# Will this change to a Trainium2 kernel pass its check?

The kernel runs 3 model parts in a row (wavlm, owsm, tinymoe) on the 8 cores of one Trainium2 chip. It is written with Tile and Bass and kept as a source tree under src/, which a build step joins into one file. The check builds it, runs it in the instruction-level simulator with the race detector on, and compares the outputs with a reference. The source before the change passes.

## The change

~~~diff
--- a/src/common/conv.py
+++ b/src/common/conv.py
@@ -1,10 +1,12 @@
-from src.common.hw import ALU
+from src.common.hw import ACT, ALU
 from src.common.mm import mm
 def diagonals(cx, out, columns):
     for j, col in enumerate(columns):
-        cx.nc.vector.tensor_scalar(out[:, j, :], cx.consts.ident[:], col, None, ALU.mult)
         if j % 3 == 2:
+            cx.nc.scalar.activation(out[:, j, :], cx.consts.ident[:], ACT.Copy, scale=col)
             yield
+        else:
+            cx.nc.vector.tensor_scalar(out[:, j, :], cx.consts.ident[:], col, None, ALU.mult)
 def convolve(cx, ps, diag, shifted, start=True):
     taps = diag.shape[1]
     for j in range(taps):
--- a/src/common/norm.py
+++ b/src/common/norm.py
@@ -15,7 +15,7 @@
         self.plan, self.name = plan, name
     def get(self, part):
         return self.plan.fresh(self.name + part)
-def layer_norm(cx, tiles, z, order, count, out, bank, gain=None, bias=None):
+def layer_norm(cx, tiles, z, order, count, out, bank, gain=None, bias=None, parts=None):
     nc = cx.nc
     m, n = z.shape[1], z.shape[2]
     c, sq, r = tiles.get("_c"), tiles.get("_sq"), tiles.get("_r")
@@ -28,7 +28,10 @@
     column_sums(cx, ps[:, 0:n], [sq[:, t, :] for t in order])
     yield
     inverse_root(cx, r[:], ps[:, 0:n], count, cx.consts.eps[:, 0:1])
-    nc.vector.tensor_tensor(out if gain is None else c[:], c[:], over(r[:], m), ALU.mult)
+    dst = out if gain is None else c[:]
+    for first, end, done in parts or [(0, m, lambda: None)]:
+        nc.vector.tensor_tensor(dst[:, first:end, :], c[:, first:end, :], over(r[:], end - first), ALU.mult)
+        done()
     if gain is not None:
         for t in range(m):
             g, b = gain[:, t : t + 1], bias[:, t : t + 1]
--- a/src/owsm/cgmlp.py
+++ b/src/owsm/cgmlp.py
@@ -3,15 +3,19 @@
 from src.common.mm import mm, over
 from src.common.norm import centre, column_sums, inverse_root
 from src.owsm.config import MLP, PAD, SEEN, TOK
-from src.owsm.handover import seen
+from src.owsm.handover import PART, seen
 MINE = MLP // CORES
 def inputs(cx, t, banks):
-    for n, i in enumerate((2, 3, 0, 1)):
-        ps = cx.arena.bank(banks[n % len(banks)], "o_in")[:, 0:TOK]
-        for k in range(SEEN):
-            mm(cx, ps, t.win[:, k, i * P : (i + 1) * P], seen(t, k), start=k == 0, stop=k == SEEN - 1)
+    order = (2, 3, 0, 1)
+    ps = {i: cx.arena.bank(bank, "o_in")[:, 0:TOK] for i, bank in zip(order, banks)}
+    for half in range(2):
+        for i in order:
+            for k in range(PART * half, PART * (half + 1)):
+                mm(cx, ps[i], t.win[:, k, i * P : (i + 1) * P], seen(t, k), start=k == 0, stop=k == SEEN - 1)
+        yield
+    for i in order:
         out = t.val[:, i % 2, :] if i > 1 else t.gate[:, i, 1 : TOK + 1]
-        cx.nc.scalar.activation(out, ps, ACT.Gelu_apprx_tanh, bias=t.bias[:, i : i + 1], scale=1.0)
+        cx.nc.scalar.activation(out, ps[i], ACT.Gelu_apprx_tanh, bias=t.bias[:, i : i + 1], scale=1.0)
 def local_stats(cx, t, bank):
     nc = cx.nc
     sums = cx.arena.bank(bank, "o_vsum")[:, 0:TOK]
--- a/src/owsm/handover.py
+++ b/src/owsm/handover.py
@@ -1,5 +1,6 @@
 from src.common.norm import layer_norm
 from src.owsm.config import D, REPEAT, SEEN
+PART = SEEN // 2
 class Narrow:
     def __init__(self, tiles):
         self.tiles = tiles
@@ -7,9 +8,12 @@
         tile = self.tiles.get(part)
         return tile if part == "_r" else tile[:, 0:SEEN, :]
 def take_over(cx, t, y0T, bank):
-    yield from layer_norm(cx, Narrow(t.norm_x), y0T, REPEAT, D, t.xmine[:], bank)
-    out = t.xh[:].rearrange("p r f n -> p r (f n)")
-    cx.exchange.gather("o_x", out, t.xmine[:].rearrange("p f n -> p (f n)"), "R p f -> S p R f")
+    def send(half):
+        at = slice(PART * half, PART * (half + 1))
+        out = t.xh[:, :, at, :].rearrange("p r f n -> p r (f n)")
+        cx.exchange.gather(f"o_x{half}", out, t.xmine[:, at, :].rearrange("p f n -> p (f n)"), "R p f -> S p R f")
+    parts = [(PART * h, PART * (h + 1), lambda h=h: send(h)) for h in range(2)]
+    yield from layer_norm(cx, Narrow(t.norm_x), y0T, REPEAT, D, t.xmine[:], bank, parts=parts)
 def seen(t, k):
     return t.xh[:, :, k, :]
 
--- a/src/owsm/merge.py
+++ b/src/owsm/merge.py
@@ -13,8 +13,10 @@
 def attention_branch(cx, t, bank):
     return branch(cx, t, bank, t.bo_rows, tiles_of(t, WO, KT // 2), [t.mixes[:, r] for r in range(KT)], 0)
 def gated_branch(cx, t, bank):
-    inputs = [t.gateds[:, r, f] for r in range(KT) for f in range(2)]
-    return branch(cx, t, bank, t.bout_rows, tiles_of(t, WOUT, KT // 2), inputs, HALF)
+    order = [(r, f) for f in range(2) for r in range(KT)]
+    weights = tiles_of(t, WOUT, KT // 2)
+    inputs = [t.gateds[:, r, f] for r, f in order]
+    return branch(cx, t, bank, t.bout_rows, [weights[2 * r + f] for r, f in order], inputs, HALF)
 def smooth(cx, t, branch_no, bank):
     first = branch_no * HALF
     ps = cx.arena.bank(bank, "o_smooth")[:, 0 : HALF * 2 * OWN].rearrange("p (m u n) -> p m u n", m=HALF, u=2)
--- a/src/owsm/mlp.py
+++ b/src/owsm/mlp.py
@@ -34,5 +34,6 @@
 def store(cx, t):
     rows = cx.outs[1][:, :]
     cx.nc.sync.dma_start(out=rows[0:OWN], in_=t.y1[:])
-    cx.nc.sync.dma_start(out=rows[OWN:].rearrange("(c n) d -> c n d", n=OWN), in_=t.y1_all, cond=cx.pid < 1)
+    out = rows[OWN:].rearrange("(c n) d -> n c d", n=OWN)
+    cx.nc.sync.dma_start(out=out, in_=t.y1_all.rearrange("c n d -> n c d"), cond=cx.pid < 1)
 
--- a/src/owsm/windows.py
+++ b/src/owsm/windows.py
@@ -13,10 +13,9 @@
     fill((v, v, v), t.sendm[:], t.parts[:, 0, :])
     out, src = (x[:].rearrange("p r u n -> p r (u n)") for x in (t.mixes, t.sendm))
     cx.exchange.scatter("o_mix", out, src, "R p S f -> S p R f")
-def send_gated(cx, t):
+def send_gated(cx, t, f):
     v, a = cx.nc.vector.tensor_copy, cx.nc.scalar.copy
-    for f in range(2):
-        fill((v, v, v) if f else (a, v, v), t.sendg[:, :, f], t.parts[:, 1 + f, :])
-    out, src = (x[:].rearrange("p r f u n -> p r (f u n)") for x in (t.gateds, t.sendg))
-    cx.exchange.scatter("o_gated", out, src, "R p S f -> S p R f")
+    fill((a, v, v), t.sendg[:, :, f], t.parts[:, 1 + f, :])
+    out, src = (x[:, :, f].rearrange("p r u n -> p r (u n)") for x in (t.gateds, t.sendg))
+    cx.exchange.scatter(f"o_gated{f}", out, src, "R p S f -> S p R f")
 
--- a/src/schedule.py
+++ b/src/schedule.py
@@ -33,7 +33,7 @@
 from src.wavlm.plan import make_plan as w_plan
 ORDERED = {getattr(mybir.EngineType, e) for e in ("PE", "Activation", "DVE", "SP")}
 TRANSFERS = ["w_mix", "w_ffn1_x", "w_ffn1_y", "w_ffn0_x", "w_ffn0_y", "w_y1", "w_y0"]
-TRANSFERS += ["o_x", "o_stats", "o_mix", "o_gated", "o_merge", "o_ffn_x", "o_ffn_y", "o_y1", "t_x", "t_parts"]
+TRANSFERS += ["o_x0", "o_x1", "o_stats", "o_mix", "o_gated0", "o_gated1", "o_merge", "o_ffn_x", "o_ffn_y", "o_y1", "t_x", "t_parts"]
 def run(tc, ins, outs):
     with tc.manual_schedule(engines=ORDERED):
         cx = Ctx(tc, ins, outs)
@@ -70,8 +70,10 @@
     w.pack.turn(7)
     w_qkv.two_heads(cx, w)
     w_qkv.third_head(cx, w)
+    attention = w_attend.attend(cx, w)
+    step(attention)
     w_qkv.values(cx, w)
-    finish(w_attend.attend(cx, w))
+    finish(attention)
     w_attend.send_mix(cx, w)
     w_load.turn_own(cx, w)
     warm(cx, 7, 14)
@@ -87,6 +89,7 @@
     f1 = w_ffn.make_ffn(cx, w, 1, ((0, 5), (6, 7)), (4, 3))
     f1.give_tokens()
     finish(f1.ups(0), zero)
+    prepared = o_prep.prepare(cx, o, 3)
     use(cx, "gelu")
     f1.activate(0)
     f0 = w_ffn.make_ffn(cx, w, 0, ((1, 2), (6, 7)), (2, 3))
@@ -96,7 +99,7 @@
     step(ups)
     cx.stream.after(cx.last_mm)
     o_load.load_qkv(cx, o)
-    finish(ups)
+    finish(ups, prepared)
     f1.activate(1)
     use(cx, "exp")
     finish(f1.downs(1))
@@ -108,7 +111,6 @@
     cx.stream.after(cx.last_mm)
     o_load.load_branches(cx, o)
     t_load.load_past(cx, t, "keys")
-    finish(o_prep.prepare(cx, o, 5))
     weave(last, ups)
     weave(o_hand.take_over(cx, o, w.y0T[:, :, W_OWN + PART :], 0), ups)
     finish(ups)
@@ -124,36 +126,39 @@
     finish(f0.downs(0))
     f0.park(w.parked)
     finish(o_prep.fold_qkv(cx, o, 5))
-    o_cgmlp.inputs(cx, o, (6, 7))
+    finish(o_cgmlp.inputs(cx, o, (6, 7, 0, 1)))
     cx.stream.after(cx.last_mm)
     o_load.load_merge(cx, o)
     o_load.load_ffn(cx, o)
     use(cx, "exp")
-    o_attend.queries_keys(cx, o, (0, 1))
-    weave(o_cgmlp.local_stats(cx, o, 4), o_attend.values(cx, o, (3, 5)))
+    o_attend.queries_keys(cx, o, (2, 3))
+    weave(o_cgmlp.local_stats(cx, o, 4), o_attend.values(cx, o, (5, 6)))
     attention, norm = o_attend.attend(cx, o, 5), o_cgmlp.norm_values(cx, o, (6, 7))
     finish(attention)
     o_win.send_mix(cx, o)
     finish(norm)
-    finish(o_cgmlp.gate(cx, o, (6, 7)))
-    o_win.send_gated(cx, o)
-    keys = t_load.turn_keys(cx, t, (0, 1))
+    cx.stream.after(cx.last_mm)
+    t_load.load_past(cx, t, "vals")
+    gate = o_cgmlp.gate(cx, o, (6, 7))
+    for f in range(2):
+        step(gate)
+        o_win.send_gated(cx, o, f)
+    finish(o_merge.attention_branch(cx, o, 0))
+    o_merge.smooth(cx, o, 0, 1)
+    keys = t_load.turn_keys(cx, t, (4, 5))
     last = w_ffn.last_norm(cx, w, 0, f0, 3)
     weave(last, keys)
-    finish(w_finish.turn_back(cx, w, 1, 4), w_finish.turn_back(cx, w, 0, 5))
-    finish(keys)
-    finish(o_merge.attention_branch(cx, o, 0))
-    o_merge.smooth(cx, o, 0, 1)
     gated = o_merge.gated_branch(cx, o, 2)
     step(gated)
     cx.stream.after(cx.last_mm)
-    t_load.load_past(cx, t, "vals")
     t_load.load_weights(cx, t)
     t_load.load_out(cx, t)
     finish(gated)
     o_merge.smooth(cx, o, 1, 3)
     ready = t_load.prepare(cx, t, (0, 1))
-    weave(o_merge.merge(cx, o, own, (4, 5)), ready)
+    merge = o_merge.merge(cx, o, own, (4, 5))
+    step(merge)
+    finish(w_finish.turn_back(cx, w, 1, 6), w_finish.turn_back(cx, w, 0, 7), keys, merge)
     weave(o_mlp.norm(cx, o, 4), ready)
     use(cx, "silu")
     f = o_mlp.make_ffn(cx, o, ((2,), (3,)), (6, 7))
@@ -182,5 +187,5 @@
     t_finish.project_out(cx, t)
     warm(cx, 7, 12)
     o_mlp.store(cx, o)
-    t_finish.add_up(cx, t, o.y1[0:SEQ, :])
+    t_finish.add_up(cx, t, o.y1T[:, :, 0:SEQ])
 
--- a/src/tinymoe/finish.py
+++ b/src/tinymoe/finish.py
@@ -1,20 +1,28 @@
-from src.common.hw import ALU, P
-from src.common.mm import mm
-from src.tinymoe.config import D, SEQ
+from src.common.hw import BF, CORES, P
+from src.common.mm import add_tiles, mm, transpose_tiles
+from src.tinymoe.config import KT, SEEN, SEQ
 def project_out(cx, t):
-    for n in range(3):
-        at = slice(512 * n, 512 * (n + 1))
-        ps = cx.arena.bank(n, "t_out")[0:SEQ, :]
-        mm(cx, ps, t.mixT2[:], t.wo2[:, at], start=True)
-        mm(cx, ps, t.mixT1[:], t.wo1[:, at], stop=True)
-        (cx.nc.vector.tensor_copy if n % 2 else cx.nc.scalar.copy)(t.parts[0:SEQ, at], ps)
+    ps = cx.arena.bank(0, "t_out")[:, 0 : KT * SEQ].rearrange("p (m n) -> p m n", m=KT)
+    for m in range(KT):
+        at = slice(P * m, P * (m + 1))
+        mm(cx, ps[:, m], t.wo2[:, at], t.mixT2[:], start=m == 0)
+        mm(cx, ps[:, m], t.wo1[:, at], t.mixT1[:], stop=True)
+    cx.nc.vector.tensor_copy(t.parts[:, 0], ps)
     whole = t.parts[:]
-    cx.exchange.to_root("t_parts", whole, lambda r: whole[SEQ * r : SEQ * (r + 1), :], t.parts[0:SEQ, :])
+    cx.exchange.to_root("t_parts", whole, lambda r: whole[:, r], t.parts[:, 0])
 def add_up(cx, t, x):
-    for n in range(3):
-        at = slice(512 * n, 512 * (n + 1))
-        ps = cx.arena.bank(3 + n, "t_sum")[0:SEQ, :]
-        mm(cx, ps, t.sel[:], t.parts[:, at], start=True, stop=True)
-        cx.nc.vector.tensor_tensor(t.y2[:, at], ps, x[:, 512 * (n % 2) : 512 * (n % 2) + 512], ALU.add)
-        cx.nc.sync.dma_start(out=cx.outs[2][:, at], in_=t.y2[:, at])
+    nc = cx.nc
+    ps = cx.arena.bank(1, "t_sum")[:, 0 : KT * SEQ].rearrange("p (m n) -> p m n", m=KT)
+    for r in range(CORES):
+        mm(cx, ps, cx.consts.ident[:], t.parts[:, r], start=r == 0)
+    add_tiles(cx, ps[:, 0:SEEN], x)
+    add_tiles(cx, ps[:, SEEN:KT], x[:, 0 : KT - SEEN], stop=True)
+    nc.vector.tensor_copy(t.y2T[:], ps)
+    halves = KT // 2
+    for h in range(2):
+        rows = cx.arena.bank(2 + h, "t_y2_ps", BF)
+        transpose_tiles(cx, [rows[0:SEQ, i * P : (i + 1) * P] for i in range(halves)], [t.y2T[:, h * halves + i] for i in range(halves)])
+        at = slice(h * halves * P, (h + 1) * halves * P)
+        (nc.vector.tensor_copy if h else nc.scalar.copy)(t.y2[:, at], rows[0:SEQ, 0 : halves * P])
+        nc.sync.dma_start(out=cx.outs[2][:, at], in_=t.y2[:, at])
 
--- a/src/tinymoe/load.py
+++ b/src/tinymoe/load.py
@@ -33,7 +33,6 @@
     ident = cx.consts.ident[0:ROWS, 0:ROWS].rearrange("p (b g) -> p b g", g=GROUP)
     with nc.allow_low_precision("sums of zeros and a one"):
         nc.vector.tensor_reduce(t.mine[:, 0:SEQ], ident, AX.X, ALU.add)
-        nc.vector.tensor_reduce(t.sel[:], cx.consts.ident[:].rearrange("p (r b) -> p b r", b=SEQ), AX.X, ALU.add)
     nc.gpsimd.memset(t.qz[:], 0.0)
     yield
     gains = t.vec.all("g_a")
--- a/src/tinymoe/plan.py
+++ b/src/tinymoe/plan.py
@@ -15,7 +15,6 @@
         wo2=([P, D], BF),
         wo1=([HD, D], BF),
         qz=([P, PAIRS, ROWS], BF),
-        sel=([P, SEQ], BF),
         h=([P, SEEN, SEQ], BF),
         sq=([P, SEEN, SEQ], BF),
         r=([P, SEQ], F32),
@@ -31,9 +30,9 @@
         mixT1=([HD, SEQ], BF),
         mx=([ROWS, 2], F32),
     )
-    t.put(Book("own"), y2=([SEQ, D], BF))
+    t.put(Book("own"), y2=([SEQ, D], BF), y2T=([P, KT, SEQ], BF))
     book = Book("swap", swap_start)
-    t.put(book, hall=([P, CORES, SEEN, SEQ], BF), parts=([P, D], BF))
+    t.put(book, hall=([P, CORES, SEEN, SEQ], BF), parts=([P, CORES, KT, SEQ], BF))
     book = cx.const_book
     t.put(book, cos=([SEQ, 4, HALF], F32), sin=([SEQ, 4, HALF], F32), turn=([SEQ, 2, HALF], BF), mine=([ROWS, P], BF))
     t.__dict__["vec"] = Pack(cx, book, "tvec", 12)
--- a/src/wavlm/finish.py
+++ b/src/wavlm/finish.py
@@ -16,6 +16,7 @@
     q.dma_start(out=head[0:PART], in_=t.y0[0:PART, b, :])
     q.dma_start(out=tail[0:TAIL], in_=t.y0[PART:OWN, b, :])
     root = cx.pid < 1
-    q.dma_start(out=head[PART:].rearrange("(c n) d -> c n d", n=PART), in_=t.y0_all[b][:, 0:PART, :], cond=root)
-    q.dma_start(out=tail[TAIL:].rearrange("(c n) d -> c n d", n=TAIL), in_=t.y0_all[b][:, PART:OWN, :], cond=root)
+    for out, n, at in ((head[PART:], PART, slice(0, PART)), (tail[TAIL:], TAIL, slice(PART, OWN))):
+        src = t.y0_all[b][:, at, :].rearrange("c n d -> n c d")
+        q.dma_start(out=out.rearrange("(c n) d -> n c d", n=n), in_=src, cond=root)
 
--- a/src/wavlm/qkv.py
+++ b/src/wavlm/qkv.py
@@ -14,6 +14,8 @@
     return ps
 def two_heads(cx, t):
     pack = t.pack
+    for s, w in enumerate((t.wq, t.wk)):
+        cx.nc.vector.tensor_copy(t.wqk2[:, :, 64 * s : 64 * s + 64], w[:, :, P:W])
     ps = contract(cx, t, 4, "w_q01", t.wq)
     put_queries(cx, t.q0[0:64], ps[0:64], pack.col("b_q")[0:64])
     put_queries(cx, t.q1[64:128], ps[64:128], pack.col("b_q")[64:128])
@@ -21,14 +23,12 @@
     cx.nc.scalar.activation(t.k01[:], ps[:], ACT.Identity, bias=pack.col("b_k"), scale=1.0)
 def third_head(cx, t):
     pack = t.pack
-    for s, w in enumerate((t.wq, t.wk)):
-        cx.nc.vector.tensor_copy(t.wqk2[:, :, 64 * s : 64 * s + 64], w[:, :, P:W])
     ps = contract(cx, t, 6, "w_qk2", t.wqk2)
     put_queries(cx, t.q2[0:64], ps[0:64], pack.col("b_q", 1)[0:64])
     cx.nc.scalar.activation(t.k2[0:64], ps[64:128, :], ACT.Identity, bias=pack.col("b_k", 1)[0:64], scale=1.0)
 def values(cx, t):
     for i in range(QT):
-        ps = cx.arena.bank(7, "w_v")
+        ps = cx.arena.bank(6 + i % 2, "w_v")
         for k in range(KT):
             mm(cx, ps[:, 0:W], t.xT[:, k, i * P : (i + 1) * P], t.wv[:, k, :], start=k == 0)
         mm(cx, ps[:, 0:W], cx.consts.ones[:], t.bv[:], stop=True)
~~~

## Review

The change splits transfers o_x and o_gated in halves, reorders schedule.py and alters tile shapes in tinymoe. Which files does the source tree hold, so that the memory plan and the arena can be found?

~~~text
$ wc -l src/*
    1 src/NAME
  206 src/build.py
   61 src/common/arena.py
   60 src/common/attention.py
   16 src/common/consts.py
   11 src/common/conv.py
   15 src/common/ctx.py
   44 src/common/exchange.py
   12 src/common/hw.py
   28 src/common/mm.py
   39 src/common/norm.py
   32 src/common/pack.py
   66 src/common/pair_ffn.py
   19 src/common/routes.py
   28 src/common/stream.py
    7 src/common/tables.py
    9 src/common/toeplitz.py
   23 src/common/weave.py
    8 src/main.py
   55 src/owsm/attend.py
   53 src/owsm/cgmlp.py
   33 src/owsm/config.py
   14 src/owsm/handover.py
   66 src/owsm/load.py
   37 src/owsm/merge.py
   37 src/owsm/mlp.py
   94 src/owsm/plan.py
   47 src/owsm/prepare.py
   21 src/owsm/windows.py
  185 src/schedule.py
   38 src/tinymoe/attend.py
   20 src/tinymoe/config.py
   19 src/tinymoe/finish.py
   53 src/tinymoe/load.py
   40 src/tinymoe/plan.py
   43 src/tinymoe/qkv.py
   61 src/wavlm/attend.py
   23 src/wavlm/config.py
   33 src/wavlm/ffn.py
   20 src/wavlm/finish.py
   65 src/wavlm/load.py
   19 src/wavlm/out_proj.py
   83 src/wavlm/plan.py
   35 src/wavlm/qkv.py
 1879 total
~~~

The listing shows 44 files, 43 of them Python, with src/common/arena.py at 61 lines. Hazards to settle: banks shared by reordered phases, and the altered tile shapes in tinymoe. What order, banks and weaves does src/schedule.py set in lines 81 to 160?

~~~text
$ cat -n src/schedule.py | sed -n '81,160p'
81	    one, zero = w_out.out_proj(cx, w, 1, 3, 4), w_out.out_proj(cx, w, 0, 1, 2)
82	    step(one, 3)
83	    step(zero)
84	    step(one)
85	    step(zero)
86	    finish(one)
87	    f1 = w_ffn.make_ffn(cx, w, 1, ((0, 5), (6, 7)), (4, 3))
88	    f1.give_tokens()
89	    finish(f1.ups(0), zero)
90	    use(cx, "gelu")
91	    f1.activate(0)
92	    f0 = w_ffn.make_ffn(cx, w, 0, ((1, 2), (6, 7)), (2, 3))
93	    f0.give_tokens()
94	    ups = f1.ups(1)
95	    finish(f0.ups(0))
96	    step(ups)
97	    cx.stream.after(cx.last_mm)
98	    o_load.load_qkv(cx, o)
99	    finish(ups)
100	    f1.activate(1)
101	    use(cx, "exp")
102	    finish(f1.downs(1))
103	    f1.give_sums()
104	    finish(f1.downs(0))
105	    ups = f0.ups(1)
106	    last = w_ffn.last_norm(cx, w, 1, f1, 0)
107	    step(last)
108	    cx.stream.after(cx.last_mm)
109	    o_load.load_branches(cx, o)
110	    t_load.load_past(cx, t, "keys")
111	    finish(o_prep.prepare(cx, o, 5))
112	    weave(last, ups)
113	    weave(o_hand.take_over(cx, o, w.y0T[:, :, W_OWN + PART :], 0), ups)
114	    finish(ups)
115	    return f0
116	def owsm(cx, w, o, t, f0):
117	    own = w.y0T[:, :, W_OWN + PART :]
118	    use(cx, "gelu")
119	    f0.activate(0)
120	    f0.activate(1)
121	    finish(o_prep.fold_inputs(cx, o, 4))
122	    finish(f0.downs(1))
123	    f0.give_sums()
124	    finish(f0.downs(0))
125	    f0.park(w.parked)
126	    finish(o_prep.fold_qkv(cx, o, 5))
127	    o_cgmlp.inputs(cx, o, (6, 7))
128	    cx.stream.after(cx.last_mm)
129	    o_load.load_merge(cx, o)
130	    o_load.load_ffn(cx, o)
131	    use(cx, "exp")
132	    o_attend.queries_keys(cx, o, (0, 1))
133	    weave(o_cgmlp.local_stats(cx, o, 4), o_attend.values(cx, o, (3, 5)))
134	    attention, norm = o_attend.attend(cx, o, 5), o_cgmlp.norm_values(cx, o, (6, 7))
135	    finish(attention)
136	    o_win.send_mix(cx, o)
137	    finish(norm)
138	    finish(o_cgmlp.gate(cx, o, (6, 7)))
139	    o_win.send_gated(cx, o)
140	    keys = t_load.turn_keys(cx, t, (0, 1))
141	    last = w_ffn.last_norm(cx, w, 0, f0, 3)
142	    weave(last, keys)
143	    finish(w_finish.turn_back(cx, w, 1, 4), w_finish.turn_back(cx, w, 0, 5))
144	    finish(keys)
145	    finish(o_merge.attention_branch(cx, o, 0))
146	    o_merge.smooth(cx, o, 0, 1)
147	    gated = o_merge.gated_branch(cx, o, 2)
148	    step(gated)
149	    cx.stream.after(cx.last_mm)
150	    t_load.load_past(cx, t, "vals")
151	    t_load.load_weights(cx, t)
152	    t_load.load_out(cx, t)
153	    finish(gated)
154	    o_merge.smooth(cx, o, 1, 3)
155	    ready = t_load.prepare(cx, t, (0, 1))
156	    weave(o_merge.merge(cx, o, own, (4, 5)), ready)
157	    weave(o_mlp.norm(cx, o, 4), ready)
158	    use(cx, "silu")
159	    f = o_mlp.make_ffn(cx, o, ((2,), (3,)), (6, 7))
160	    f.give_tokens()
~~~

In lines 140 to 156 turn_keys used banks (0, 1) and finish(keys) stood ahead of merge; the change runs turn_keys in banks (4, 5) beside merge in (4, 5). How does src/common/arena.py turn books into addresses, and banks into slots with waits?

~~~text
$ cat -n src/common/arena.py | sed -n '1,61p'
1	from contextlib import ExitStack
2	from dataclasses import dataclass
3	from concourse import bass
4	from src.common.hw import BANK, F32, P, size_of
5	KB = 1024
6	SIZES = {
7	    "const": 9.5,
8	    "swap": 24.25,
9	    "attn": 54,
10	    "ffn": 37,
11	    "work": 22,
12	    "mid": 46,
13	    "own": 15.25,
14	}
15	REGIONS, _at = {}, 0
16	for _name, _kb in SIZES.items():
17	    REGIONS[_name] = (int(_at * KB), int(_kb * KB))
18	    _at += _kb
19	class Book:
20	    def __init__(self, region, start=0):
21	        self.base, self.size = REGIONS[region]
22	        self.at, self.region = start, region
23	    def take(self, shape, dtype):
24	        n = size_of(dtype)
25	        for d in shape[1:]:
26	            n *= d
27	        n = -(-n // 32) * 32
28	        here = self.at
29	        self.at += n
30	        assert self.at <= self.size, f"region {self.region}: {self.at} of {self.size} bytes"
31	        return self.base + here
32	@dataclass
33	class Slot:
34	    offset: int
35	    shape: tuple
36	    dtype: object
37	class Arena:
38	    def __init__(self, tc):
39	        self.tc, self.stack = tc, ExitStack()
40	        self.sbuf = self.stack.enter_context(tc.tile_pool(name="arena", bufs=1))
41	        self.psum = self.stack.enter_context(tc.tile_pool(name="banks", bufs=1, space=bass.MemoryType.PSUM))
42	    def tile(self, slot, name):
43	        return self.sbuf.tile(list(slot.shape), slot.dtype, name=name, offset=slot.offset)
44	    def bank(self, i, name, dtype=F32, banks=1):
45	        cols = banks * BANK // size_of(dtype)
46	        return self.psum.tile([P, cols], dtype, name=name, offset=i * BANK)
47	    def close(self):
48	        self.stack.close()
49	class Plan:
50	    def __init__(self, arena, prefix):
51	        self.__dict__.update(arena=arena, prefix=prefix, slots={})
52	    def put(self, book, **tiles):
53	        for name, (shape, dtype) in tiles.items():
54	            self.slots[name] = Slot(book.take(shape, dtype), shape, dtype)
55	    def fresh(self, name):
56	        return self.arena.tile(self.slots[name], self.prefix + name)
57	    def __getattr__(self, name):
58	        if name not in self.slots:
59	            raise AttributeError(name)
60	        self.__dict__[name] = self.fresh(name)
61	        return self.__dict__[name]
~~~

src/common/arena.py places a tile at the region base plus the running offset and makes it at first use. The offsets of tiles in the plan files depend on the constants of the config files, which have not been shown. Which values do KT and SEQ take in src?

~~~text
$ grep -rnE '^[A-Z][A-Z0-9_, ]* = ' src
src/tinymoe/config.py:1:D, SEQ, PAST, HD, GROUP = 1536, 16, 512, 64, 3
src/tinymoe/config.py:2:KT = D // 128
src/tinymoe/config.py:3:SEEN = 8
src/tinymoe/config.py:4:REPEAT = list(range(8)) + list(range(4))
src/tinymoe/config.py:5:QW = GROUP * HD
src/tinymoe/config.py:6:W = QW + 2 * HD
src/tinymoe/config.py:7:ROWS = SEQ * GROUP
src/tinymoe/config.py:8:PAIRS = SEQ // 2
src/tinymoe/config.py:9:ST = PAST // 128
src/tinymoe/config.py:10:HALF = HD // 2
src/tinymoe/config.py:11:SCALE = 0.125
src/tinymoe/config.py:12:EIGHT = ("core_a", "core_b", "hbm")
src/tinymoe/config.py:13:SHARDS = {
src/wavlm/config.py:1:D, HID, TOK, BLOCK = 768, 3072, 1024, 512
src/wavlm/config.py:2:KT, HT = D // 128, HID // 256
src/wavlm/config.py:3:HEADS, HD = 3, 64
src/wavlm/config.py:4:W = HEADS * HD
src/wavlm/config.py:5:QT = BLOCK // 128
src/wavlm/config.py:6:PART = 16
src/wavlm/config.py:7:OWN = QT * PART
src/wavlm/config.py:8:TAIL = OWN - PART
src/wavlm/config.py:9:SPAN = BLOCK + 2 * PART
src/wavlm/config.py:10:SCALE = 0.125
src/wavlm/config.py:11:J4 = ("core_b", "hbm")
src/wavlm/config.py:12:SHARDS = {
src/wavlm/plan.py:6:UP = [f"up{i}" for i in range(KT // 2)]
src/wavlm/plan.py:7:DOWN = [f"down{i}" for i in range(HT // 4)]
src/schedule.py:34:ORDERED = {getattr(mybir.EngineType, e) for e in ("PE", "Activation", "DVE", "SP")}
src/schedule.py:35:TRANSFERS = ["w_mix", "w_ffn1_x", "w_ffn1_y", "w_ffn0_x", "w_ffn0_y", "w_y1", "w_y0"]
src/common/arena.py:5:KB = 1024
src/common/arena.py:6:SIZES = {
src/common/stream.py:2:RING = 14
src/common/stream.py:3:WAIT = mybir.DependencyInfo(mybir.DependencyClass.Sync, mybir.DependencyReason.DATA)
src/common/tables.py:1:SETS = {
src/common/routes.py:4:ARMS = 128
src/common/toeplitz.py:2:QUARTER = 32
src/common/attention.py:5:AHEAD = 3
src/common/exchange.py:5:POOL = [mybir.EngineType.Pool]
src/common/hw.py:2:BF = mybir.dt.bfloat16
src/common/hw.py:3:F32 = mybir.dt.float32
(73 lines in all)
~~~

The new parts tile keeps 8*12*16*2 = 3072 bytes, equal to 1536*2. The shared banks remain. What does src/tinymoe/load.py do in turn_keys, and which banks and tiles are used?

~~~text
$ cat -n src/tinymoe/load.py | sed -n '1,53p'
1	from src.common.hw import ALU, AX, BF, P
2	from src.common.mm import transpose_tiles
3	from src.tinymoe.config import GROUP, HALF, HD, KT, PAIRS, PAST, QW, ROWS, SCALE, SEEN, SEQ, ST
4	def load_vectors(cx, t):
5	    t.vec.add("g_a", cx.ins["tinymoe_g_a"][:])
6	    loads = list(t.vec.loads)
7	    for i, key in enumerate(("cos", "sin")):
8	        loads.append((t.turn[:, i, :], cx.ins["tinymoe_" + key][:, :].to_broadcast([SEQ, HALF])))
9	    cx.stream.load([t.vec.tiles.rows[:], t.turn[:]], loads)
10	def load_past(cx, t, name):
11	    past = cx.ins[f"tinymoe_{name[0]}_past"][:, :, :, :].rearrange("b o (p s) e -> p (b o) (s e)", p=P)
12	    tile = getattr(t, name)
13	    flat = tile[:].rearrange("p b s e -> p b (s e)")
14	    cx.stream.load([tile[:]], [(flat[:, b : b + 4, :], past[:, b : b + 4, :]) for b in range(0, SEQ, 4)])
15	def load_weights(cx, t):
16	    pairs, at = [], 0
17	    for key, n in (("q", QW), ("k", HD), ("v", HD)):
18	        w = cx.ins["tinymoe_w_" + key][:, :].rearrange("(k p) n -> p k n", p=P)
19	        pairs += [(t.w[:, k : k + 6, at : at + n], w[:, k : k + 6, :]) for k in (0, 6)]
20	        at += n
21	    cx.stream.load([t.w[:]], pairs)
22	def load_out(cx, t):
23	    wo = cx.ins["tinymoe_w_o"]
24	    cx.stream.load([t.wo2[:], t.wo1[:]], [(t.wo2[:], wo[0:P, :]), (t.wo1[:], wo[P:QW, :])])
25	def prepare(cx, t, banks):
26	    nc = cx.nc
27	    t.vec.turn(banks[0])
28	    for i, tile in enumerate((t.cos, t.sin)):
29	        for j in range(4):
30	            nc.vector.tensor_scalar(tile[:, j, :], t.turn[:, i, :], SCALE if j < GROUP else 1.0, None, ALU.mult)
31	    yield
32	    nc.gpsimd.memset(t.mine[:], 0.0)
33	    ident = cx.consts.ident[0:ROWS, 0:ROWS].rearrange("p (b g) -> p b g", g=GROUP)
34	    with nc.allow_low_precision("sums of zeros and a one"):
35	        nc.vector.tensor_reduce(t.mine[:, 0:SEQ], ident, AX.X, ALU.add)
36	        nc.vector.tensor_reduce(t.sel[:], cx.consts.ident[:].rearrange("p (r b) -> p b r", b=SEQ), AX.X, ALU.add)
37	    nc.gpsimd.memset(t.qz[:], 0.0)
38	    yield
39	    gains = t.vec.all("g_a")
40	    for k in range(KT):
41	        nc.vector.tensor_scalar(t.w[:, k, :], t.w[:, k, :], gains[:, k : k + 1], None, ALU.mult)
42	        if k % 4 == 3:
43	            yield
44	    nc.vector.tensor_tensor(t.w[:, 0:4, :], t.w[:, 0:4, :], t.w[:, SEEN:KT, :], ALU.add)
45	    yield
46	def turn_keys(cx, t, banks):
47	    for p in range(PAIRS):
48	        ps = cx.arena.bank(banks[p % 2], "t_keysT_ps", BF)
49	        for half in range(2):
50	            out = ps[64 * half : 64 * half + 64]
51	            transpose_tiles(cx, [out[:, s * P : (s + 1) * P] for s in range(ST)], [t.keys[:, 2 * p + half, s, :] for s in range(ST)])
52	        (cx.nc.vector.tensor_copy if p % 2 else cx.nc.scalar.copy)(t.keysT[:, p, 0:PAST], ps[:, 0:PAST])
53	        yield
~~~

turn_keys is a generator, and its stepping is decided elsewhere. What do step, finish, weave and warm in src/common/weave.py do with a generator that has further yields?

~~~text
$ cat -n src/common/weave.py | sed -n '1,23p'
1	from src.common.hw import P
2	from src.common.mm import mm
3	def step(stage, chunks=1):
4	    for _ in range(chunks):
5	        next(stage, None)
6	def finish(*stages):
7	    for stage in stages:
8	        for _ in stage:
9	            pass
10	def weave(main, *fillers):
11	    queue = list(fillers)
12	    for _ in main:
13	        while queue:
14	            try:
15	                next(queue[0])
16	                break
17	            except StopIteration:
18	                queue.pop(0)
19	def warm(cx, bank, n):
20	    ps = cx.arena.bank(bank, "warm")
21	    z = cx.consts.zeros
22	    for _ in range(n):
23	        mm(cx, ps[:], z[:, 0:P], z[:], start=True, stop=True)
~~~

turn_keys reuses banks 4 and 5 after step(merge), which was also given 4 and 5. Does merge in src/owsm/merge.py hold either bank across its first yield?

~~~text
$ cat -n src/owsm/merge.py | sed -n '1,37p'
1	from src.common.conv import convolve
2	from src.common.hw import P
3	from src.common.mm import add_tiles, bias_rows, mm, project, run
4	from src.owsm.config import HALF, KT, OWN, WIDE
5	from src.owsm.plan import MERGE, WO, WOUT
6	def tiles_of(t, names, per):
7	    return [getattr(t, n)[:, k, :] for n in names for k in range(per)]
8	def branch(cx, t, bank, rows, weights, inputs, first):
9	    ps = cx.arena.bank(bank, "o_branch")[:, 0 : HALF * 2 * WIDE].rearrange("p (m u n) -> p m u n", m=HALF, u=2)
10	    mm(cx, ps, rows[:], t.edge[:], start=True)
11	    yield from project(cx, ps, weights, inputs, HALF, each=16)
12	    cx.nc.scalar.copy(t.pair[:, first : first + HALF], ps)
13	def attention_branch(cx, t, bank):
14	    return branch(cx, t, bank, t.bo_rows, tiles_of(t, WO, KT // 2), [t.mixes[:, r] for r in range(KT)], 0)
15	def gated_branch(cx, t, bank):
16	    inputs = [t.gateds[:, r, f] for r in range(KT) for f in range(2)]
17	    return branch(cx, t, bank, t.bout_rows, tiles_of(t, WOUT, KT // 2), inputs, HALF)
18	def smooth(cx, t, branch_no, bank):
19	    first = branch_no * HALF
20	    ps = cx.arena.bank(bank, "o_smooth")[:, 0 : HALF * 2 * OWN].rearrange("p (m u n) -> p m u n", m=HALF, u=2)
21	    for i in range(HALF):
22	        convolve(cx, ps[:, i], t.mdiag[:, first + i], lambda j: t.pair[:, first + i, :, j : j + OWN], start=i == 0)
23	    cx.nc.vector.tensor_copy(t.m[:, first : first + HALF], ps)
24	def merge(cx, t, xown, banks):
25	    weights = tiles_of(t, MERGE, HALF)
26	    ps = cx.arena.bank(banks[0], "o_merge")[:, 0 : KT * OWN].rearrange("p (m n) -> p m n", m=KT)
27	    run(project(cx, ps, weights, [t.m[:, k, 1, :] for k in range(KT)], KT, first=True))
28	    cx.nc.vector.tensor_copy(t.part[:], ps)
29	    cx.exchange.swap("o_merge", t.back[:], t.part[:])
30	    ps = cx.arena.bank(banks[1], "o_merge")[:, 0 : KT * OWN].rearrange("p (m n) -> p m n", m=KT)
31	    bias_rows(cx, ps, t.mb_rows, 0, KT, OWN)
32	    add_tiles(cx, ps[:, 0:6, :], xown)
33	    add_tiles(cx, ps[:, 6:8, :], xown[:, 0:2, :])
34	    run(project(cx, ps, weights, [t.m[:, k, 0, :] for k in range(KT)], KT, last=False))
35	    yield
36	    add_tiles(cx, ps, t.back[:], stop=True)
37	    cx.nc.scalar.copy(t.x2[:], ps)
~~~

merge allocates bank 5 at src/owsm/merge.py line 30 and still uses it after its yield at lines 36 and 37. How many times do last_norm in src/wavlm/ffn.py and its layer norm yield, so that the number of turn_keys steps taken before the merge can be counted?

~~~text
$ cat -n src/wavlm/ffn.py | sed -n '1,33p'
1	from src.common.hw import ACT
2	from src.common.norm import layer_norm
3	from src.common.pair_ffn import PairFfn
4	from src.wavlm.config import D, HT, KT, OWN
5	from src.wavlm.plan import DOWN, UP
6	def make_ffn(cx, t, b, up_banks, down_banks):
7	    get = lambda name: getattr(t, f"{name}{b}")
8	    return PairFfn(
9	        cx,
10	        name=f"w_ffn{b}",
11	        x=get("x")[:],
12	        residual=get("x")[:],
13	        peer=get("peer"),
14	        hid=get("hid"),
15	        part=get("part"),
16	        back=get("back"),
17	        up=[getattr(t, UP[k // 2])[:, k % 2, :] for k in range(KT)],
18	        down=[getattr(t, DOWN[k // 4])[:, k % 4, :] for k in range(HT)],
19	        up_rows=t.bup_rows,
20	        down_rows=t.bdown_rows,
21	        act=ACT.Gelu_apprx_tanh,
22	        up_banks=up_banks,
23	        down_banks=down_banks,
24	        copy=cx.nc.vector.tensor_copy,
25	    )
26	def last_norm(cx, t, b, f, norm_bank):
27	    post = getattr(t, f"post{b}")
28	    if f.parked is None:
29	        cx.nc.scalar.copy(post[:], f.finish())
30	    else:
31	        f.finish_parked(post[:])
32	    out = t.y0T[:, :, b * OWN : (b + 1) * OWN]
33	    yield from layer_norm(cx, getattr(t, f"norm{b}"), post[:], range(KT), D, out, norm_bank, t.pack.all("g_m"), t.pack.all("b_m"))
~~~

The yields of the wrapper last_norm come from the common norm. How many yields has layer_norm in src/common/norm.py?

~~~text
$ cat -n src/common/norm.py | sed -n '1,39p'
1	from src.common.hw import ACT, ALU, BF, F32, P
2	from src.common.mm import mm, over
3	def column_sums(cx, out, tiles):
4	    for i, t in enumerate(tiles):
5	        mm(cx, out, cx.consts.ones[:], t, start=i == 0, stop=i == len(tiles) - 1)
6	def centre(cx, out, z, sums, count):
7	    m = z.shape[1]
8	    cx.nc.vector.scalar_tensor_tensor(out, over(sums, m), -1.0 / count, z, ALU.mult, ALU.add)
9	def inverse_root(cx, out, sums, count, eps):
10	    cx.nc.scalar.activation(out, sums, ACT.Ln, bias=eps, scale=1.0 / count)
11	    cx.nc.scalar.activation(out, out, ACT.Exp, scale=-0.5)
12	class NormTiles:
13	    def __init__(self, plan, book, name, m, n):
14	        plan.put(book, **{name + "_c": ([P, m, n], BF), name + "_sq": ([P, m, n], BF), name + "_r": ([P, n], F32)})
15	        self.plan, self.name = plan, name
16	    def get(self, part):
17	        return self.plan.fresh(self.name + part)
18	def layer_norm(cx, tiles, z, order, count, out, bank, gain=None, bias=None):
19	    nc = cx.nc
20	    m, n = z.shape[1], z.shape[2]
21	    c, sq, r = tiles.get("_c"), tiles.get("_sq"), tiles.get("_r")
22	    ps = cx.arena.bank(bank, "ln_sums")
23	    column_sums(cx, ps[:, 0:n], [z[:, t, :] for t in order])
24	    yield
25	    centre(cx, c[:], z, ps[:, 0:n], count)
26	    nc.vector.tensor_tensor(sq[:], c[:], c[:], ALU.mult)
27	    ps = cx.arena.bank(bank, "ln_vars")
28	    column_sums(cx, ps[:, 0:n], [sq[:, t, :] for t in order])
29	    yield
30	    inverse_root(cx, r[:], ps[:, 0:n], count, cx.consts.eps[:, 0:1])
31	    nc.vector.tensor_tensor(out if gain is None else c[:], c[:], over(r[:], m), ALU.mult)
32	    if gain is not None:
33	        for t in range(m):
34	            g, b = gain[:, t : t + 1], bias[:, t : t + 1]
35	            if t % 2:
36	                nc.scalar.activation(out[:, t, :], c[:, t, :], ACT.Identity, bias=b, scale=g)
37	            else:
38	                nc.vector.tensor_scalar(out[:, t, :], c[:, t, :], g, b, ALU.mult, ALU.add)
39	    yield
~~~

layer_norm yields three times, so weave runs turn_keys for p 0, 1, 2; p 3, 5, 7 then take bank 5 before merge resumes. What do the pages say of a tile whose place is allocated again while uses remain?

~~~text
$ grep -rnE '(deadlock|released?|overlap|stale|slot).*(tile|alloc|pool|offset|use|access)' docs
(library or docs, not printed)
~~~

docs/trainium-docs/programming-models/02-tile.md line 48 says that the first write into a tile placed with offset= is held back until older tiles written in the same place have been used for the last time, and line 246 that a release depends on every accessor. What do lines 44 to 68 say of a read of the earlier tile afterwards?

~~~text
$ cat -n docs/trainium-docs/programming-models/02-tile.md | sed -n '44,68p'
(library or docs, not printed)
~~~

Lines 48 and 62 of 02-tile.md showed that the first write of a tile placed with offset= waits for the last use of the earlier tile in its place, and that one instruction which reads a tile and writes a second one in the same place ends the compile in a deadlock. Do transpose_tiles and add_tiles in src/common/mm.py both issue on PE, whose order schedule.py line 34 fixes?

~~~text
$ cat -n src/common/mm.py | sed -n '1,28p'
1	from src.common.hw import P
2	def mm(cx, out, lhsT, rhs, start=False, stop=False):
3	    cx.last_mm = cx.nc.tensor.matmul(out, lhsT, rhs, start=start, stop=stop, skip_group_check=True)
4	def spread(ap, n):
5	    p, m = ap.shape
6	    return ap.unsqueeze(2).to_broadcast([p, m, n])
7	def over(ap, m):
8	    p, n = ap.shape
9	    return ap.unsqueeze(1).to_broadcast([p, m, n])
10	def bias_rows(cx, out, rows, first, count, n):
11	    total = rows.shape[0]
12	    sel = cx.consts.ident[0:total, first : first + count]
13	    mm(cx, out, rows[0:total, :], spread(sel, n), start=True)
14	def add_tiles(cx, out, tiles, stop=False):
15	    mm(cx, out, cx.consts.ident[:], tiles, stop=stop)
16	def project(cx, out, weights, inputs, m_tiles, first=False, last=True, each=None):
17	    n, done = len(weights), 0
18	    for k in range(n):
19	        for m in range(m_tiles):
20	            mm(cx, out[:, m], weights[k][:, m * P : (m + 1) * P], inputs[k], start=first and not done, stop=last and k == n - 1)
21	            done += 1
22	            if each and done % each == 0:
23	                yield
24	def run(stage):
25	    for _ in stage:
26	        pass
27	def transpose_tiles(cx, out, tiles):
28	    return [cx.nc.tensor.transpose(o, t, cx.consts.ident[0 : t.shape[0], 0 : t.shape[0]]) for o, t in zip(out, tiles)][0]
~~~

src/common/mm.py lines 3, 15 and 28 put the add_tiles of merge and the transposes of turn_keys on nc.tensor. The bank 5 cycle rests on lines that were read; a refusal of the split broadcasts or of Copy with a column scale stays open. Does the check stop on that cycle of waits?

## Verdict

1. The change splits o_x and o_gated, moves o_prep.prepare, the vals load and the attention branch, and runs turn_keys in banks (4, 5) beside merge in (4, 5).
2. Before, turn_keys used (0, 1) and finish(keys) stood ahead of merge (schedule.py 140-156).
3. Now weave(last, keys) takes three steps, because layer_norm yields three times (norm.py 24, 29, 39). PAIRS is 16 // 2 = 8, so p = 3 to 7 remain.
4. step(merge) allocates bank 5 at merge.py 30, fills it and yields at 35; lines 36 and 37 still use it. The new finish runs keys before merge, and p = 3 takes banks[1] = 5 (tinymoe/load.py 48).
5. 02-tile.md line 48: the first write waits for the last use of the earlier tile. The transposes of p = 3 (mm.py 28) wait for add_tiles and the copy of merge, but add_tiles (mm.py 15) stands behind them on PE, whose order is fixed (schedule.py 34). That is a cycle.
6. Closed: parts keeps 8*12*16*2 = 3072 bytes, equal to 1536*2 (tinymoe/config.py 1-2).
7. Open, weighed lower: limits on the split broadcasts, Copy with a column scale, banks of owsm attention, values and turn_back, and the add_up lifetimes.

Forecast: deadlock.

## The check

~~~text
tile_stack_wavlm_owsm_tinymoe.py: 42 modules, 1743 lines
E   concourse.bass_interp.DeadlockException: Deadlock detected!
E   Tile t_keysT_ps_3934 (needed by I-3935, InstMatmult from src/common/mm.py:28) is waiting for a slot of tag 'offset=10240 bytes=2048 bufs=1 align_bytes=32' of pool 'banks' (bufs=1); all of that tag's slots are held by o_merge_3591.
E   If the tiles on a line above must be live at the same time, raise bufs= for their tag or give some of them another tag.
E   If tiles on the same bytes must be live at the same time, give one of them other bytes, for example with offset= or a larger ring window.
Core 0 deadlocked waiting for tile slot t_keysT_ps_3934 (space=PSUM, bytes=262144, tag=Some("offset=10240 bytes=2048 bufs=1 align_bytes=32_banks_100")) in I-3935
(cores stuck: [0]; every core's waits and its program are in check.log)
1 failed
~~~

## Finding the cause

The build stopped at t_keysT_ps waiting for a bank at offset 10240, which is 5*2048, held by o_merge, as traced. One cure would be to give turn_keys banks that nothing holds. Where does the changed src/schedule.py use banks 0 and 1 around turn_keys, and where does ready first run?

~~~text
$ cat -n src/schedule.py | sed -n '118,191p'
118	def owsm(cx, w, o, t, f0):
119	    own = w.y0T[:, :, W_OWN + PART :]
120	    use(cx, "gelu")
121	    f0.activate(0)
122	    f0.activate(1)
123	    finish(o_prep.fold_inputs(cx, o, 4))
124	    finish(f0.downs(1))
125	    f0.give_sums()
126	    finish(f0.downs(0))
127	    f0.park(w.parked)
128	    finish(o_prep.fold_qkv(cx, o, 5))
129	    finish(o_cgmlp.inputs(cx, o, (6, 7, 0, 1)))
130	    cx.stream.after(cx.last_mm)
131	    o_load.load_merge(cx, o)
132	    o_load.load_ffn(cx, o)
133	    use(cx, "exp")
134	    o_attend.queries_keys(cx, o, (2, 3))
135	    weave(o_cgmlp.local_stats(cx, o, 4), o_attend.values(cx, o, (5, 6)))
136	    attention, norm = o_attend.attend(cx, o, 5), o_cgmlp.norm_values(cx, o, (6, 7))
137	    finish(attention)
138	    o_win.send_mix(cx, o)
139	    finish(norm)
140	    cx.stream.after(cx.last_mm)
141	    t_load.load_past(cx, t, "vals")
142	    gate = o_cgmlp.gate(cx, o, (6, 7))
143	    for f in range(2):
144	        step(gate)
145	        o_win.send_gated(cx, o, f)
146	    finish(o_merge.attention_branch(cx, o, 0))
147	    o_merge.smooth(cx, o, 0, 1)
148	    keys = t_load.turn_keys(cx, t, (4, 5))
149	    last = w_ffn.last_norm(cx, w, 0, f0, 3)
150	    weave(last, keys)
151	    gated = o_merge.gated_branch(cx, o, 2)
152	    step(gated)
153	    cx.stream.after(cx.last_mm)
154	    t_load.load_weights(cx, t)
155	    t_load.load_out(cx, t)
156	    finish(gated)
157	    o_merge.smooth(cx, o, 1, 3)
158	    ready = t_load.prepare(cx, t, (0, 1))
159	    merge = o_merge.merge(cx, o, own, (4, 5))
160	    step(merge)
161	    finish(w_finish.turn_back(cx, w, 1, 6), w_finish.turn_back(cx, w, 0, 7), keys, merge)
162	    weave(o_mlp.norm(cx, o, 4), ready)
163	    use(cx, "silu")
164	    f = o_mlp.make_ffn(cx, o, ((2,), (3,)), (6, 7))
165	    f.give_tokens()
166	    finish(f.ups(0))
167	    f.activate(0)
168	    step(ready, 3)
169	    finish(f.ups(1))
170	    f.activate(1)
171	    finish(f.downs(1))
172	    f.give_sums()
173	    use(cx, "exp")
174	    finish(f.downs(0))
175	    step(ready, 3)
176	    cx.nc.scalar.copy(o.y1T[:], f.finish())
177	    w_finish.store(cx, w, 1)
178	    w_finish.store(cx, w, 0)
179	    return ready
180	def tinymoe(cx, w, o, t, ready):
181	    t_qkv.norm_input(cx, t, o.y1T[:, :, 0:SEQ])
182	    o_mlp.turn_back(cx, o, 6)
183	    finish(ready)
184	    warm(cx, 7, 12)
185	    t_qkv.project_new(cx, t)
186	    t_attend.attend(cx, t)
187	    t_finish.project_out(cx, t)
188	    warm(cx, 7, 12)
189	    o_mlp.store(cx, o)
190	    t_finish.add_up(cx, t, o.y1T[:, :, 0:SEQ])
~~~

The later part of src/schedule.py was asked just before; turn_back also runs between the two steps of merge. Which bank does turn_back in src/wavlm/finish.py take, and does it consume it before it ends?

~~~text
$ cat -n src/wavlm/finish.py | sed -n '1,22p'
1	from src.common.hw import BF, CORES
2	from src.common.mm import transpose_tiles
3	from src.wavlm.config import BLOCK, D, KT, OWN, PART, TAIL
4	def turn_back(cx, t, b, bank):
5	    ps = cx.arena.bank(bank, "w_y0_ps", BF)
6	    at = slice(b * OWN, (b + 1) * OWN)
7	    transpose_tiles(cx, [ps[0:OWN, k * 128 : (k + 1) * 128] for k in range(KT)], [t.y0T[:, k, at] for k in range(KT)])
8	    yield
9	    cx.nc.vector.tensor_copy(t.y0[:, b, :], ps[0:OWN, 0:D])
10	    whole = t.y0_all[b]
11	    cx.exchange.to_root(f"w_y{b}", whole, lambda r: whole[r - 1], t.y0[:, b, :])
12	def store(cx, t, b):
13	    rows = cx.outs[0][BLOCK * b : BLOCK * (b + 1), :]
14	    head, tail = rows[0 : CORES * PART], rows[CORES * PART :]
15	    q = cx.nc.sync
16	    q.dma_start(out=head[0:PART], in_=t.y0[0:PART, b, :])
17	    q.dma_start(out=tail[0:TAIL], in_=t.y0[PART:OWN, b, :])
18	    root = cx.pid < 1
19	    for out, n, at in ((head[PART:], PART, slice(0, PART)), (tail[TAIL:], TAIL, slice(PART, OWN))):
20	        src = t.y0_all[b][:, at, :].rearrange("c n d -> n c d")
21	        q.dma_start(out=out.rearrange("(c n) d -> n c d", n=n), in_=src, cond=root)
~~~

schedule.py shows attention_branch in bank 0 and smooth in bank 1 ended at lines 146 and 147, ahead of turn_keys, and ready first runs at line 162, after it; turn_back takes banks 6 and 7. Banks 0 and 1 are thus free from line 148 to 161. Does the kernel pass when turn_keys takes them?

The message names t_keysT_ps waiting for the PSUM place at offset 10240 = 5*2048, held by o_merge. Line 148 of src/schedule.py gives turn_keys banks (4, 5), the change's choice. The weave at line 150 takes three of its eight steps, since layer_norm yields three times. step(merge) at line 160 then allocates bank 5 (merge.py, second o_merge) and stops at its yield, before its last add_tiles and the copy to x2. Line 161 runs the other keys steps ahead of merge. The step p = 3 takes bank 5, so its first transpose waits for the last use of o_merge, while the add_tiles of merge stands behind that transpose in the fixed order of PE. Neither can start.

~~~diff
--- a/src/schedule.py
+++ b/src/schedule.py
@@ -145,7 +145,7 @@
         o_win.send_gated(cx, o, f)
     finish(o_merge.attention_branch(cx, o, 0))
     o_merge.smooth(cx, o, 0, 1)
-    keys = t_load.turn_keys(cx, t, (4, 5))
+    keys = t_load.turn_keys(cx, t, (0, 1))
     last = w_ffn.last_norm(cx, w, 0, f0, 3)
     weave(last, keys)
     gated = o_merge.gated_branch(cx, o, 2)
~~~

The build likely gets past the cycle, because banks 0 and 1 have no open user from line 148 to line 161. The run then likely passes with outputs that match the reference. The largest remaining doubt is a fault that the cycle hid, such as in the split transfers or in add_up.

~~~text
tile_stack_wavlm_owsm_tinymoe.py: 42 modules, 1743 lines
Relative error of output 0 in the simulator: 5.339e-03
Relative error of output 1 in the simulator: 7.684e-03
Relative error of output 2 in the simulator: 8.363e-03
1 passed
~~~

## Why

Line 148 of the changed schedule.py gives turn_keys banks (4, 5), and merge also has (4, 5). weave(last, keys) takes three of the eight turn_keys steps, since layer_norm yields three times. step(merge) later leaves its second o_merge tile open in bank 5, and line 161 runs the rest of keys before merge resumes. Step p = 3 takes bank 5, so its first transpose waits for o_merge, while merge's last add_tiles stands behind that transpose in the manual PE order. Tile's scheduler stopped the build, naming t_keysT_ps waiting for the place held by o_merge. With line 148 alone changed to banks (0, 1), the check passed.

In these runs, turn_keys failed where its remaining steps took the bank that merge held across its yield, and held in banks 0 and 1, which merge does not use.

Read before the verdict: src/schedule.py:81-160, src/common/arena.py:1-61, src/tinymoe/load.py:1-53, src/common/weave.py:1-23, src/owsm/merge.py:1-37, src/wavlm/ffn.py:1-33, src/common/norm.py:1-39, docs/trainium-docs/programming-models/02-tile.md:44-68, src/common/mm.py:1-28.
